# Will this change to a Trainium2 kernel pass its check?

The kernel runs 3 model parts in a row (swinl, fnetl, tinyllama) on the 8 cores of one Trainium2 chip. It is written with Tile and Bass and kept as a source tree under src/, which a build step joins into one file. The check builds it, runs it in the instruction-level simulator with the race detector on, and compares the outputs with a reference. The source before the change passes.

## The change

~~~diff
--- a/src/schedule.py
+++ b/src/schedule.py
@@ -73,7 +73,7 @@
     k.exchange.send("x_got", k.t["x_got"][:], k.t["x_own"][:], k.at["x_own"], rearrange="R (S b) f -> S (R b) f")
     nc.scalar.preload_act_table(ACT.Gelu_apprx_tanh)
     fnetl_loads.channels(k, "sin_d", k.pool_side, k.rank_pool)
-    k.stream.pieces(6, k.at["mix_got2"])
+    k.stream.pieces(7, k.at["mix_got2_sent"], k.at["x_got_sent"])
     consts.one_hot(k, 7)
     tables.spread(k, 2)
     consts.mean8(k, 3)
@@ -95,7 +95,7 @@
     ln_mid.to_channels(k)
     warm(k, 14, 7, hot(k, "w_v"))
     ln_mid.send(k, "d", k.at["h2cg"])
-    k.stream.pieces(2, k.at["h2cg"], k.at["x1_1"], *(k.at[f"mix_got{m}_sent"] for m in range(3)))
+    k.stream.pieces(3, k.at["x1o_sent"], k.at["x1_1"], *(k.at[f"mix_got{m}_sent"] for m in range(3)))
     k.pe.wait(k.at["w_up1"])
     warm(k, 8, 7, hot(k))
     mlp.up(k, "c", (4, 5, 6))
@@ -106,11 +106,11 @@
     warm(k, 2, 0, hot(k))
 def fnetl(k):
     t, both = k.t, (k.dve, k.act)
+    k.stream.pieces(2, *(k.at[f"redc{i}_sent"] for i in range(3)))
     for i in range(3):
         fourier.add(k, i)
     warm(k, 2, 0, hot(k))
     fourier.send_rows(k)
-    k.stream.pieces(1, k.at["redc2"])
     fourier.positions(k, 2, 1, 7, k.dve)
     warm(k, 2, 0, hot(k))
     fourier.channels(k, 2, 0, both)
@@ -123,7 +123,7 @@
     tokens.begin_first(k, 2, 6)
     tokens.add(k, "yf2", 2, 6)
     tokens.first(k, (2,), (6,), (lambda: tokens.begin_first(k, 0, 2), lambda: tokens.begin_first(k, 1, 3)))
-    k.stream.pieces(3, k.at["yf2"])
+    k.stream.pieces(4, k.at["yf2_sent"])
     tokens.send_transposed(k, "xT2", t["x1hi"][:, 2, :], 2, k.at["x1hi2"], 7, k.dve)
     tokens.low_part(k, 2)
     for a in range(2):
@@ -131,7 +131,7 @@
         tokens.add(k, f"yf{a}", a, 2 + a)
     mlp.down(k, "d", 0, 0, (k.act, k.act))
     warm(k, 2, 7, hot(k))
-    k.stream.pieces(4, k.at["xT2"])
+    k.stream.pieces(5, k.at["xT2_sent"])
     tokens.first(k, (0, 1), (2, 3), (lambda: fnetl_mlp.up(k, 2, 3, (4, 5, 0, 1)), tokens.nothing))
     fnetl_mlp.down(k, 2, 2, 4, both)
     fnetl_mlp.send(k, 2)
@@ -139,7 +139,7 @@
         tokens.send_transposed(k, f"xT{a}", t["x1hi"][:, a, :], a, k.at[f"x1hi{a}"], (7, 6)[a], k.dve)
     for a in range(2):
         tokens.low_part(k, a)
-    k.stream.pieces(3, k.at["red2_2"])
+    k.stream.pieces(3, k.at["red2_2_sent"])
     tokens.begin_second(k, 2, 6)
     for i in (1, 2):
         mlp.down(k, "d", i, (0, 4)[i % 2], (k.act, k.act))
@@ -147,7 +147,7 @@
     tokens.add(k, "red2_2", 2, 6)
     tokens.second(k, (2,), (6,), (tokens.nothing, lambda: mlp.critical_rows(k, 2)))
     tokens.send_transposed(k, "z", t["y1o"][:, 2, :], 2, k.at["y1o2"], 7, k.dve)
-    k.stream.until("w_dn3_3", k.at["z"])
+    k.stream.until("w_dn3_3", k.at["z_sent"])
     for i in range(3):
         mlp.send(k, "d", i)
     ln_mid.send(k, "e")
@@ -162,8 +162,7 @@
     fnetl_mlp.down(k, 1, 0, 6, (k.act, k.act))
     fnetl_mlp.send(k, 1)
     mlp.finish(k, "d", 2, ((32, 64), (64, 80)), k.at["y0c0"], k.at["y0c1"])
-    mlp.send_rows(k, k.at["y0d1"])
-    k.pool.wait(k.at["y0c1"])
+    mlp.send_rows(k, "y0cd", 2, 6, k.at["y0c1"], k.at["y0d1"])
     down.pad(k)
     mlp.up(k, "e", (6, 7, 3))
     gate_up.matmuls(k, range(8, 12))
@@ -175,11 +174,11 @@
     tokens.send_rows(k, 2)
     gate_up.matmuls(k, range(12, 16), (1,))
     gate_up.silu(k, 1)
-    gate_up.transpose(k, 0, 4)
+    gate_up.transpose(k, 0, 1)
     for a in range(2):
         tokens.begin_second(k, a, 2 + a)
     down.first_half(k)
-    gate_up.transpose(k, 1, 5)
+    gate_up.transpose(k, 1, 4)
     down.second_half(k)
     for a in range(2):
         tokens.add(k, f"red2_{a}", a, 2 + a)
@@ -189,5 +188,5 @@
     down.finish(k)
     for a in range(2):
         tokens.send_rows(k, a)
-    mlp.send_last_rows(k, k.at["y0e1"])
+    mlp.send_rows(k, "y0e", 0, 2, k.at["y0e1"])
 
--- a/src/stores.py
+++ b/src/stores.py
@@ -1,5 +1,5 @@
 ARRIVALS = {
-    "y0g": ("y0ng", "y0ng_own"),
+    "y0g": ("y0cd",),
     "y0ge": ("y0e",),
     "z_rows": ("y1g2",),
     "y1g": ("y1g0", "y1g1"),
--- a/src/swinl/mlp.py
+++ b/src/swinl/mlp.py
@@ -1,4 +1,3 @@
-from src.common.gather import to_rank0
 from src.common.lanes import copy
 from src.common.types import ACT, OP
 from src.swinl.config import BATCHES, HIDDEN_TILES
@@ -90,9 +89,7 @@
         k.act.wait(k.pe.mark(inst))
         k.at[f"y0c{n}"] = copy(k, k.act, t["y0"][64:128, 384 * n : 384 * n + 384], out[64:128, :])
         k.give([k.at[f"y0c{n}"]], b0 + n)
-def send_rows(k, *after):
-    rows = lambda r: [(k.t["y0g"][16 * r : 16 * r + 16, g - 2, :], k.t["y0"][16 * g : 16 * g + 16, :]) for g in range(2, 8)]
-    to_rank0(k, "y0ng", rows, *after)
-def send_last_rows(k, *after):
-    k.exchange.send("y0e", k.t["y0ge"][:], k.t["y0"][:32, :], *after, repeat="R (g b) c -> S (R b) g c", sizes={"g": 2})
+def send_rows(k, name, g, n, *after):
+    dst = k.t["y0ge"][:] if g == 0 else k.t["y0g"][:, g - 2 : g - 2 + n, :]
+    k.exchange.send(name, dst, k.t["y0"][16 * g : 16 * (g + n), :], *after, repeat="R (g b) c -> S (R b) g c", sizes={"g": n})
 
~~~

## Review

The diff changes the counts and wait marks given to k.stream.pieces and k.stream.until in src/schedule.py, several of them ending in _sent. Where are stream.pieces, the _sent marks, the send names y0ng and y0cd and the tile y0ge defined or used in src/?

~~~text
$ grep -rnE 'stream\.|_sent|def pieces|def until|y0ng|y0cd|y0ge|y0g\b|to_rank0|"y0e"' src
src/swinl/mlp.py:1:from src.common.gather import to_rank0
src/swinl/mlp.py:94:    rows = lambda r: [(k.t["y0g"][16 * r : 16 * r + 16, g - 2, :], k.t["y0"][16 * g : 16 * g + 16, :]) for g in range(2, 8)]
src/swinl/mlp.py:95:    to_rank0(k, "y0ng", rows, *after)
src/swinl/mlp.py:97:    k.exchange.send("y0e", k.t["y0ge"][:], k.t["y0"][:32, :], *after, repeat="R (g b) c -> S (R b) g c", sizes={"g": 2})
src/swinl/plan.py:54:    ("y0g", "out", 0, [128, 6, 768], BF16),
src/swinl/plan.py:55:    ("y0ge", "out", 9216, [128, 2, 768], BF16),
src/schedule.py:44:        k.stream.add(loads)
src/schedule.py:47:    k.stream.until("w_k1")
src/schedule.py:49:    k.stream.until("w_v1")
src/schedule.py:67:    k.stream.until("w_o", k.at["s2"])
src/schedule.py:76:    k.stream.pieces(6, k.at["mix_got2"])
src/schedule.py:98:    k.stream.pieces(2, k.at["h2cg"], k.at["x1_1"], *(k.at[f"mix_got{m}_sent"] for m in range(3)))
src/schedule.py:113:    k.stream.pieces(1, k.at["redc2"])
src/schedule.py:126:    k.stream.pieces(3, k.at["yf2"])
src/schedule.py:134:    k.stream.pieces(4, k.at["xT2"])
src/schedule.py:142:    k.stream.pieces(3, k.at["red2_2"])
src/schedule.py:150:    k.stream.until("w_dn3_3", k.at["z"])
src/common/stream.py:18:    def until(self, last, *after):
src/common/stream.py:22:    def pieces(self, n, *after):
src/common/exchange.py:11:        k.at[name + "_sent"] = sent, k.nc.gpsimd.remote_dma_broadcast_local_sem_inc
src/common/exchange.py:12:        k.sent.append(k.at[name + "_sent"])
src/common/gather.py:7:def to_rank0(k, name, pieces, *after):
src/common/gather.py:8:    got, sent = k.tc.alloc_semaphore(f"{name}_got", fresh=True), k.tc.alloc_semaphore(f"{name}_sent")
src/tinyllama/down.py:23:        lane.wait(m, *(k.at[f"redd{i}_sent"] for i in range(3)))
src/fnetl/mlp.py:33:        lane.wait(last[n], k.at[f"yf{a}_sent"])
src/fnetl/fourier.py:59:        lane.wait(k.at[f"yf_mm{a}_{n}"], k.at["x1o_sent"])
src/stores.py:2:    "y0g": ("y0ng", "y0ng_own"),
src/stores.py:3:    "y0ge": ("y0e",),
src/stores.py:13:        (y0[256:, :].rearrange("(g p) c -> p g c", p=128), t["y0g"][:]),
src/stores.py:16:        (y0[:256, :].rearrange("(g p) c -> p g c", p=128), t["y0ge"][:]),
~~~

The grep placed until and pieces at src/common/stream.py:18 and 22, the _sent marks at src/common/exchange.py:11, and y0g and y0ge at src/swinl/plan.py:54-55. How does the stream choose its engine, place each piece in memory and guard the place against earlier readers?

~~~text
$ cat -n src/common/stream.py | sed -n '1,60p'
1	RING = 3
2	HEAD = 11
3	PIECE = 4096
4	class Stream:
5	    def __init__(self, k):
6	        self.k, self.n, self.queue, self.begun = k, 0, [], []
7	        self.ring = [k.tc.alloc_semaphore(f"load_{i}") for i in range(RING + HEAD)]
8	    def add(self, loads):
9	        for name, dst, src in loads:
10	            rows = dst.shape[1] if len(dst.shape) == 3 else 1
11	            step = rows
12	            while step > 1 and 2 * step * dst.shape[-1] > PIECE:
13	                step = -(-step // 2)
14	            for lo in range(0, rows, step):
15	                hi = min(lo + step, rows)
16	                part = (dst, src) if rows == 1 else (dst[:, lo:hi, :], src[:, lo:hi, :])
17	                self.queue.append((name if hi == rows else None, *part))
18	    def until(self, last, *after):
19	        self.k.sp.wait(*after)
20	        while self.issue() != last:
21	            pass
22	    def pieces(self, n, *after):
23	        self.k.sp.wait(*after)
24	        for _ in range(n):
25	            self.issue()
26	    def issue(self):
27	        k = self.k
28	        name, dst, src = self.queue.pop(0)
29	        i, turn = (RING + self.n, 0) if self.n < HEAD else ((self.n - HEAD) % RING, (self.n - HEAD) // RING)
30	        self.n += 1
31	        if turn:
32	            k.sp.wait((self.ring[i], 16 * turn))
33	        k.nc.sync.dma_start(out=dst, in_=src).then_inc(self.ring[i], 16)
34	        self.begun.append((self.ring[i], 16 * (turn + 1)))
35	        if name:
36	            k.at[name], self.begun = self.begun, []
37	        return name
38	class Side:
39	    def __init__(self, k, lane, name):
40	        self.k, self.lane, self.name, self.n = k, lane, name, 0
41	    def load(self, parts, *after):
42	        sem = self.k.tc.alloc_semaphore(f"{self.name}_{self.n}")
43	        self.n += 1
44	        self.lane.wait(*after)
45	        for dst, src in parts:
46	            self.lane.e.dma_start(out=dst, in_=src).then_inc(sem, 16)
47	        return sem, 16 * len(parts)
~~~

stream.py lines 18-37 show that a piece has the waits of its caller and its ring turn, and that line 33 issues it on nc.sync; placement was not in those lines. What do the _sent and plain marks of exchange.send in src/common/exchange.py, found by the first grep, count, and on which engine are sends issued?

~~~text
$ cat -n src/common/exchange.py | sed -n '1,60p'
1	class Exchange:
2	    def __init__(self, k):
3	        self.k, self.n = k, 0
4	    def send(self, name, dst, src, *after, **form):
5	        k, tc = self.k, self.k.tc
6	        got, sent = tc.alloc_semaphore(f"got_{self.n}", fresh=True), tc.alloc_semaphore(f"sent_{self.n}")
7	        self.n += 1
8	        k.pool.wait(*after)
9	        i = k.nc.gpsimd.remote_dma_broadcast_einops(dst, src, remote_sem=got, local_sem=sent, **form)
10	        k.at[name] = got, i.ins.remote_sem_inc()
11	        k.at[name + "_sent"] = sent, k.nc.gpsimd.remote_dma_broadcast_local_sem_inc
12	        k.sent.append(k.at[name + "_sent"])
~~~

exchange.py lines 8-12 show sends issued on nc.gpsimd after pool waits; the plain mark is the remote semaphore got and _sent is the local semaphore sent, so the two marks count on different semaphores. Which bytes do the streamed weights and the exchanged tiles hold in src/swinl/plan.py, the file the first grep printed?

~~~text
$ cat -n src/swinl/plan.py | sed -n '1,70p'
1	from src.common.types import BF16, F32
2	PLAN = [
3	    ("w_q", "w_in", 0, [128, 6, 384], BF16),
4	    ("w_k", "w_in", 4608, [128, 6, 384], BF16),
5	    ("w_v", "w_in", 9216, [128, 6, 384], BF16),
6	    ("vtab", "w_in", 13824, [128, 3, 480], BF16),
7	    ("w_o", "w_o", 0, [128, 6, 768], BF16),
8	    ("w_up1", "w_mlp1", 0, [128, 6, 384], BF16),
9	    ("w_dn1", "w_mlp1", 4608, [128, 3, 768], BF16),
10	    ("colb", "const", 1152, [128, 48], BF16),
11	    ("rows", "const", 1248, [6, 128], BF16),
12	    ("cols", "const", 1504, [128, 60], F32),
13	    ("b_o", "const", 1760, [1, 768], BF16),
14	    ("b_dn1", "const", 3296, [1, 768], BF16),
15	    ("st1", "const", 4832, [128, 2, 12], F32),
16	    ("mv1", "const", 4928, [128, 2, 4], F32),
17	    ("mx", "const", 4960, [128, 6, 4], F32),
18	    ("rs", "const", 5056, [128, 3, 8], F32),
19	    ("st2", "const", 5152, [128, 12], F32),
20	    ("mv2", "const", 5216, [128, 4], F32),
21	    ("xw", "w_in", 16704, [128, 2, 768], BF16),
22	    ("p", "w_in", 19776, [128, 2, 4, 256], BF16),
23	    ("xn", "w_l3", 0, [128, 2, 768], BF16),
24	    ("hT", "w_l3", 3072, [128, 6, 256], BF16),
25	    ("qT", "w_l3", 6144, [128, 3, 256], BF16),
26	    ("kT", "w_l3", 7680, [128, 3, 256], BF16),
27	    ("v", "w_l3", 9216, [128, 2, 12, 33], BF16),
28	    ("pT", "w_l3", 25088, [128, 4, 8, 128], BF16),
29	    ("mix", "w_l3", 14912, [128, 3, 2, 128], BF16),
30	    ("mix_got", "w_l3", 17984, [128, 3, 2, 128], BF16),
31	    ("mixT", "w_l3", 19520, [128, 2, 3, 4, 32], BF16),
32	    ("x_own", "w_l3", 33280, [128, 768], BF16),
33	    ("x_got", "w_l3", 21056, [128, 768], BF16),
34	    ("b_v", "w_l3", 24128, [1, 384], BF16),
35	    ("x1", "x2", 0, [128, 768], F32),
36	    ("xn2", "x2", 3072, [128, 768], BF16),
37	    ("y0", "x2", 4608, [128, 768], BF16),
38	    ("h2c", "x2", 6144, [128, 6, 48], BF16),
39	    ("h2d", "x2", 6720, [128, 6, 48], BF16),
40	    ("h2e", "x2", 7296, [128, 6, 32], BF16),
41	    ("h2cg", "w_l3", 45056, [128, 8, 6, 48], BF16),
42	    ("hidc", "w_l3", 49664, [128, 3, 3, 128], BF16),
43	    ("partc", "w_l3", 51968, [128, 6, 384], BF16),
44	    ("redc", "w_l3", 56576, [128, 6, 384], BF16),
45	    ("h2dg", "w_in", 0, [128, 8, 6, 48], BF16),
46	    ("hidd", "w_in", 4608, [128, 3, 3, 128], BF16),
47	    ("partd", "w_in", 6912, [128, 3, 768], BF16),
48	    ("redd", "w_in", 11520, [128, 3, 768], BF16),
49	    ("rede", "w_in", 16128, [128, 2, 768], BF16),
50	    ("h2eg", "w_in", 0, [128, 8, 6, 32], BF16),
51	    ("hide", "x2", 21856, [128, 3, 2, 128], BF16),
52	    ("parte", "w_dft", 27648, [128, 2, 768], BF16),
53	    ("x1c", "w_o", 0, [128, 768], BF16),
54	    ("y0g", "out", 0, [128, 6, 768], BF16),
55	    ("y0ge", "out", 9216, [128, 2, 768], BF16),
56	]
~~~

swinl/plan.py lines 23-34 and 41-44 put x_got at 21056, h2cg at 45056, partc at 51968 and redc at 56576 of arena w_l3; y0g and y0ge lie at out 0 and 9216. The name w_dn3_3 of schedule.py:150 suggests a third weight file. Which bytes of w_l3 does src/tinyllama/plan.py give to streamed weights, if it exists like src/tinyllama/down.py?

~~~text
$ cat -n src/tinyllama/plan.py | sed -n '1,60p'
1	from src.common.types import BF16, F32
2	PLAN = [
3	    ("w_gate", "w_l3", 0, [128, 16, 704], BF16),
4	    ("w_up3", "w_l3", 22528, [128, 16, 704], BF16),
5	    ("w_dn3", "w_l3", 45056, [128, 6, 2048], BF16),
6	    ("g_rows", "const", 7168, [16, 128], BF16),
7	    ("g_col", "const", 7424, [128, 16], F32),
8	    ("ms", "const", 7488, [128, 8], F32),
9	    ("rms_own", "w_dft", 32320, [128, 2], F32),
10	    ("rms", "w_dft", 32352, [128, 2], F32),
11	    ("square", "w_dft", 32384, [128, 128], BF16),
12	    ("hT3", "w_dft", 0, [128, 16, 128], BF16),
13	    ("th", "w_dft", 4096, [128, 704], F32),
14	    ("hid3", "w_dft", 6912, [128, 704], BF16),
15	    ("hidT3", "w_in", 4608, [128, 6, 128], BF16),
16	    ("part3", "w_in", 6912, [128, 2048], BF16),
17	    ("y2", "w_in", 21248, [128, 512], BF16),
18	    ("gated", "w_dft", 8704, [128, 704], F32),
19	    ("red3", "x2", 17760, [96, 2048], BF16),
20	    *((f"y2g{n}", "x2", 7680 + 1024 * n, [128, 512], BF16) for n in range(4)),
21	]
~~~

tinyllama/plan.py lines 3-5 put w_gate at 0, w_up3 at 22528 and w_dn3 at 45056 of w_l3, over the w_l3 tiles of swinl/plan.py. In which order and with which row slices are these weights queued, and who else in src/ plans a tile into w_l3?

~~~text
$ grep -rnE 'w_gate|w_up3|w_dn3|"w_l3"|RESIDENT|def loads|def weights' src
src/swinl/plan.py:23:    ("xn", "w_l3", 0, [128, 2, 768], BF16),
src/swinl/plan.py:24:    ("hT", "w_l3", 3072, [128, 6, 256], BF16),
src/swinl/plan.py:25:    ("qT", "w_l3", 6144, [128, 3, 256], BF16),
src/swinl/plan.py:26:    ("kT", "w_l3", 7680, [128, 3, 256], BF16),
src/swinl/plan.py:27:    ("v", "w_l3", 9216, [128, 2, 12, 33], BF16),
src/swinl/plan.py:28:    ("pT", "w_l3", 25088, [128, 4, 8, 128], BF16),
src/swinl/plan.py:29:    ("mix", "w_l3", 14912, [128, 3, 2, 128], BF16),
src/swinl/plan.py:30:    ("mix_got", "w_l3", 17984, [128, 3, 2, 128], BF16),
src/swinl/plan.py:31:    ("mixT", "w_l3", 19520, [128, 2, 3, 4, 32], BF16),
src/swinl/plan.py:32:    ("x_own", "w_l3", 33280, [128, 768], BF16),
src/swinl/plan.py:33:    ("x_got", "w_l3", 21056, [128, 768], BF16),
src/swinl/plan.py:34:    ("b_v", "w_l3", 24128, [1, 384], BF16),
src/swinl/plan.py:41:    ("h2cg", "w_l3", 45056, [128, 8, 6, 48], BF16),
src/swinl/plan.py:42:    ("hidc", "w_l3", 49664, [128, 3, 3, 128], BF16),
src/swinl/plan.py:43:    ("partc", "w_l3", 51968, [128, 6, 384], BF16),
src/swinl/plan.py:44:    ("redc", "w_l3", 56576, [128, 6, 384], BF16),
src/schedule.py:150:    k.stream.until("w_dn3_3", k.at["z"])
src/common/arena.py:9:    "w_l3": 69632,
src/tinyllama/down.py:10:        inst = nc.tensor.matmul(k.arena.bank(BANKS[n]), lhsT=t["hidT3"][:w, m, :], rhs=t["w_dn3"][:w, m, 512 * n : 512 * n + 512], start=m == 0, stop=m == HID_TILES - 1)
src/tinyllama/down.py:14:    k.pe.wait(k.at["hidT3_0"], k.at["w_dn3_0"], k.at["w_dn3_1"])
src/tinyllama/down.py:19:    k.pe.wait(k.at["hidT3_1"], *(k.at[f"w_dn3_{i}"] for i in range(4)))
src/tinyllama/plan.py:3:    ("w_gate", "w_l3", 0, [128, 16, 704], BF16),
src/tinyllama/plan.py:4:    ("w_up3", "w_l3", 22528, [128, 16, 704], BF16),
src/tinyllama/plan.py:5:    ("w_dn3", "w_l3", 45056, [128, 6, 2048], BF16),
src/tinyllama/loads.py:5:        out.append((f"w_dn3_{i}", t["w_dn3"][:, lo:hi, :], tiled(src[128 * lo : 128 * hi, :])))
src/tinyllama/loads.py:6:    return out + [("w_dn3_3", t["w_dn3"][:64, 5, :], src[640:, :])]
src/tinyllama/loads.py:10:        for name, src in (("w_gate", "tinyllama_w_gate"), ("w_up3", "tinyllama_w_up")):
src/tinyllama/gate_up.py:12:        k.pe.wait(k.at[f"hT3_{kt}"], k.at[f"w_gate{kt // 4}"], k.at[f"w_up3{kt // 4}"])
src/tinyllama/gate_up.py:15:            for b, w in zip(BANKS[c], ("w_gate", "w_up3")):
src/shards.py:20:        "tinyllama_w_gate": (None, ALL),
~~~

The grep showed src/tinyllama/loads.py:5-10 building the pieces in slices, and that only src/swinl/plan.py and src/tinyllama/plan.py plan into w_l3. What is the exact order and size of each piece of w_gate, w_up3 and w_dn3?

~~~text
$ cat -n src/tinyllama/loads.py | sed -n '1,40p'
1	from src.swinl.loads import tiled
2	def stream_down(k):
3	    t, src, out = k.t, k.ins["tinyllama_w_down"], []
4	    for i, (lo, hi) in enumerate(((0, 2), (2, 4), (4, 5))):
5	        out.append((f"w_dn3_{i}", t["w_dn3"][:, lo:hi, :], tiled(src[128 * lo : 128 * hi, :])))
6	    return out + [("w_dn3_3", t["w_dn3"][:64, 5, :], src[640:, :])]
7	def stream_gate_up(k):
8	    t, ins, out = k.t, k.ins, []
9	    for i in range(4):
10	        for name, src in (("w_gate", "tinyllama_w_gate"), ("w_up3", "tinyllama_w_up")):
11	            out.append((f"{name}{i}", t[name][:, 4 * i : 4 * i + 4, :], tiled(ins[src][512 * i : 512 * i + 512, :])))
12	    return out
13	def small(k):
14	    k.at["g_rows"] = k.sp_side.load([(k.t["g_rows"][:], k.ins["tinyllama_g_m"].rearrange("(k c) -> k c", c=128))])
~~~

The same grep and the diff point to src/schedule.py for what is issued ahead of each stream call. What is queued before w_gate, and which readers and waits stand around schedule.py:44-113?

~~~text
$ cat -n src/schedule.py | sed -n '34,112p'
34	    nc, t = k.nc, k.t
35	    for loads in (
36	        swinl_loads.stream(k),
37	        swinl_loads.stream_out(k),
38	        swinl_loads.stream_mlp(k),
39	        fnetl_loads.stream_tables(k),
40	        fnetl_loads.stream(k),
41	        tiny_loads.stream_gate_up(k),
42	        tiny_loads.stream_down(k),
43	    ):
44	        k.stream.add(loads)
45	    nc.scalar.preload_act_table(ACT.Exp)
46	    swinl_loads.small(k)
47	    k.stream.until("w_k1")
48	    swinl_loads.tables(k, k.sp_side, 1, 2)
49	    k.stream.until("w_v1")
50	    swinl_loads.small_late(k)
51	    fnetl_loads.small(k)
52	    tiny_loads.small(k)
53	    consts.first(k)
54	    k.pe.wait(k.at["ident"])
55	    warm(k, 46, 7, t["ident"], 128)
56	    ln_in.normalize(k)
57	    ln_in.columns(k)
58	    warm(k, 8, 7, t["ident"], 128)
59	    consts.reversal(k)
60	    k.at["v_ones"] = k.pool.mark(nc.gpsimd.memset(t["v"][:, :, :, 32:33], 1.0))
61	    nc.gpsimd.remote_dma_hostgen_rebase()
62	    ln_in.transposed(k)
63	    consts.windows(k)
64	    consts.small(k, fnetl_config.EPS)
65	    k.rank_pool = nc.gpsimd.partition_id()
66	def second_loads(k):
67	    k.stream.until("w_o", k.at["s2"])
68	    swinl_loads.block(k, k.rank_pool, k.at["s2"])
69	    fnetl_loads.channels(k, "cos_d", k.pool_side, k.rank_pool)
70	def swinl(k):
71	    nc = k.nc
72	    attention.run(k, lambda: second_loads(k))
73	    k.exchange.send("x_got", k.t["x_got"][:], k.t["x_own"][:], k.at["x_own"], rearrange="R (S b) f -> S (R b) f")
74	    nc.scalar.preload_act_table(ACT.Gelu_apprx_tanh)
75	    fnetl_loads.channels(k, "sin_d", k.pool_side, k.rank_pool)
76	    k.stream.pieces(6, k.at["mix_got2"])
77	    consts.one_hot(k, 7)
78	    tables.spread(k, 2)
79	    consts.mean8(k, 3)
80	    inputs.gain(k, 7)
81	    oproj.begin(k)
82	    warm(k, 10, 6, hot(k, "w_v"))
83	    mix.transpose(k, 0, 4)
84	    ln_in.more_columns(k)
85	    mix.transpose(k, 1, 5)
86	    oproj.add(k, 0)
87	    mix.transpose(k, 2, 3)
88	    oproj.add(k, 1)
89	    oproj.residual(k)
90	    oproj.add(k, 2)
91	    warm(k, 4, 7, hot(k, "w_v"))
92	    ln_mid.normalize(k)
93	    ln_mid.transposed(k)
94	    ln_mid.send(k, "c")
95	    ln_mid.to_channels(k)
96	    warm(k, 14, 7, hot(k, "w_v"))
97	    ln_mid.send(k, "d", k.at["h2cg"])
98	    k.stream.pieces(2, k.at["h2cg"], k.at["x1_1"], *(k.at[f"mix_got{m}_sent"] for m in range(3)))
99	    k.pe.wait(k.at["w_up1"])
100	    warm(k, 8, 7, hot(k))
101	    mlp.up(k, "c", (4, 5, 6))
102	    mlp.down_channels(k, (0, 1, 7))
103	    fourier.begin(k)
104	    mlp.up(k, "d", (4, 5, 6))
105	    tables.transpose(k, (0, 1, 7))
106	    warm(k, 2, 0, hot(k))
107	def fnetl(k):
108	    t, both = k.t, (k.dve, k.act)
109	    for i in range(3):
110	        fourier.add(k, i)
111	    warm(k, 2, 0, hot(k))
112	    fourier.send_rows(k)
~~~

The loads of tinyllama/loads.py:9-11 and stream.py:12-14 give two pieces per gate or up slice, alternating; schedule.py:35-43 queues stream_mlp, stream_tables and fnetl's stream ahead of them, with sizes not yet shown. How many pieces are those, and where do they lie?

~~~text
$ grep -rnE 'def stream|tiled\(|append\(\(|return \[|"w_(mlp[0-9]*|dft|o|fn[a-z0-9]*)", [0-9]+|"(x1o|x1hi|partc|tab[a-z]*)"' src
src/swinl/ln_mid.py:59:    k.exchange.send("x1o", t["x1o"][:], t["x1c"][80:128, :], k.at["x1c0"], k.at["x1c1"], rearrange="R (a b) (S c) -> S (R b) a c", sizes={"a": 3, "S": 8})
src/swinl/mlp.py:56:        done.append(copy(k, lane, t["partc"][:, j, :], out))
src/swinl/mlp.py:59:            dst, src = (t[name][:, j - 1 : j + 1, :].rearrange("p k r -> p (k r)") for name in ("redc", "partc"))
src/swinl/plan.py:7:    ("w_o", "w_o", 0, [128, 6, 768], BF16),
src/swinl/plan.py:8:    ("w_up1", "w_mlp1", 0, [128, 6, 384], BF16),
src/swinl/plan.py:9:    ("w_dn1", "w_mlp1", 4608, [128, 3, 768], BF16),
src/swinl/plan.py:43:    ("partc", "w_l3", 51968, [128, 6, 384], BF16),
src/swinl/plan.py:52:    ("parte", "w_dft", 27648, [128, 2, 768], BF16),
src/swinl/plan.py:53:    ("x1c", "w_o", 0, [128, 768], BF16),
src/swinl/loads.py:5:def tiled(src):
src/swinl/loads.py:7:def stream(k):
src/swinl/loads.py:13:            out.append((f"w_{n}{m}", t["w_" + n][:, :, c], runs(ins["swinl_w_" + n])[:, :, c]))
src/swinl/loads.py:15:def stream_out(k):
src/swinl/loads.py:16:    return [("w_o", k.t["w_o"][:], tiled(k.ins["swinl_w_o"]))]
src/swinl/loads.py:17:def stream_mlp(k):
src/swinl/loads.py:19:    return [("w_up1", t["w_up1"][:], runs(ins["swinl_w_up"])), ("w_dn1", t["w_dn1"][:], runs(ins["swinl_w_down"]))]
src/swinl/loads.py:29:    rows.append((t["b_v"][:], ins["swinl_b_v"][:].unsqueeze(0)))
src/schedule.py:127:    tokens.send_transposed(k, "xT2", t["x1hi"][:, 2, :], 2, k.at["x1hi2"], 7, k.dve)
src/schedule.py:139:        tokens.send_transposed(k, f"xT{a}", t["x1hi"][:, a, :], a, k.at[f"x1hi{a}"], (7, 6)[a], k.dve)
src/common/arena.py:34:        return [n for n, (a, b) in self.span.items() if n != name and a < hi and lo < b]
src/common/stream.py:17:                self.queue.append((name if hi == rows else None, *part))
src/common/stream.py:34:        self.begun.append((self.ring[i], 16 * (turn + 1)))
src/common/gather.py:25:    k.sent.append((sent, 16 * n))
src/tinyllama/plan.py:9:    ("rms_own", "w_dft", 32320, [128, 2], F32),
src/tinyllama/plan.py:10:    ("rms", "w_dft", 32352, [128, 2], F32),
src/tinyllama/plan.py:11:    ("square", "w_dft", 32384, [128, 128], BF16),
src/tinyllama/plan.py:12:    ("hT3", "w_dft", 0, [128, 16, 128], BF16),
src/tinyllama/plan.py:13:    ("th", "w_dft", 4096, [128, 704], F32),
src/tinyllama/plan.py:14:    ("hid3", "w_dft", 6912, [128, 704], BF16),
src/tinyllama/plan.py:18:    ("gated", "w_dft", 8704, [128, 704], F32),
src/tinyllama/loads.py:2:def stream_down(k):
src/tinyllama/loads.py:5:        out.append((f"w_dn3_{i}", t["w_dn3"][:, lo:hi, :], tiled(src[128 * lo : 128 * hi, :])))
src/tinyllama/loads.py:7:def stream_gate_up(k):
src/tinyllama/loads.py:11:            out.append((f"{name}{i}", t[name][:, 4 * i : 4 * i + 4, :], tiled(ins[src][512 * i : 512 * i + 512, :])))
src/build.py:80:            self.edits.append((line, col, old, new))
src/build.py:89:            self.edits.append((n.lineno, n.col_offset, n.end_col_offset, new))
src/build.py:103:                        self.edits.append((a.lineno, a.col_offset, a.end_col_offset, f"{a.name} as {self.prefix}{short}"))
src/build.py:105:                        self.edits.append((a.lineno, a.col_offset, a.end_col_offset, f"{a.name}, {short} as {self.prefix}{short}"))
src/build.py:108:            self.edits.append((n.lineno, n.col_offset, n.end_col_offset, "global " + ", ".join(self.prefix + x for x in n.names)))
src/build.py:152:        return [x.decode() for x in lines]
(70 lines in all)
~~~

That list was cut short of its 70 lines: swinl/loads.py:19 queues w_up1 and w_dn1, which stream.py:12-14 split into two pieces each, but fnetl's loads were not shown. How many pieces do stream_tables and stream, named at schedule.py:39-40, add before w_gate?

~~~text
$ cat -n src/fnetl/loads.py | sed -n '1,50p'
1	import concourse.bass as bass
2	from src.fnetl.config import NORM_ROWS
3	from src.swinl.loads import runs, tiled
4	def stream_tables(k):
5	    return [(name, k.t["t_rows"][:, j], tiled(k.ins["fnetl_" + name])) for j, name in enumerate(("cos_t", "sin_t"))]
6	def stream(k):
7	    return [("w_up2", k.t["w_up2"][:], tiled(k.ins["fnetl_w_m0up"])), ("w_dn2", k.t["w_dn2"][:], runs(k.ins["fnetl_w_m0down"]))]
8	def channels(k, name, side, rank):
9	    i = ("cos_d", "sin_d").index(name)
10	    rows = lambda j: k.ins["fnetl_" + name][bass.ds(rank * 16 + 128 * j, 16), :]
11	    k.at[name] = side.load([(k.t["cs"][16 * j : 16 * j + 16, i, :], rows(j)) for j in range(8)])
12	def small(k):
13	    names = ["fnetl_" + n for n in (*NORM_ROWS, "b_m0down")]
14	    parts = [(k.t["rows2"][:, i, :], k.ins[n].rearrange("(h c) -> h c", c=128)) for i, n in enumerate(names)]
15	    parts.append((k.t["b_up2b"][:], k.ins["fnetl_b_m0up"].rearrange("(p k) -> p k", p=128)))
16	    k.at["rows2"] = k.sp_side.load(parts)
~~~

fnetl/loads.py:4-7 shows four loads, cos_t and sin_t in t_rows, w_up2 and w_dn2, but not their shapes. From the diff and plans: where do t_rows, w_up2 and w_dn2 lie, who shares arena out with y0g, which banks do gate_up and down use, and which sends define the _sent marks?

~~~text
$ grep -rnE '\("(t_rows|w_up2|w_dn2)"|"out", [0-9]|^BANKS|exchange\.send\(|arena\.take\(.*4|"w_mlp2", [0-9]|t_rows"' src
src/swinl/mix.py:13:    k.exchange.send(f"mix_got{m}", t["mix_got"][:, m], t["mix"][:, m], k.at[f"mix{m}"], rearrange="R (S b) i c -> S (R b) i c")
src/swinl/ln_mid.py:48:        k.exchange.send(f"h2{batch}g{i}", out, src[:, lo:hi, :].rearrange("p k c -> p (k c)"), ready, *after, repeat="R p c -> S p R c")
src/swinl/ln_mid.py:59:    k.exchange.send("x1o", t["x1o"][:], t["x1c"][80:128, :], k.at["x1c0"], k.at["x1c1"], rearrange="R (a b) (S c) -> S (R b) a c", sizes={"a": 3, "S": 8})
src/swinl/mlp.py:60:            k.exchange.send(f"redc{j // 2}", dst, src, done[-2:], rearrange="R (S b) f -> S (R b) f")
src/swinl/mlp.py:63:    k.exchange.send(f"red{batch}{i}", dst, src, k.at[f"part{batch}{i}"], *after, rearrange="R (S b) f -> S (R b) f")
src/swinl/mlp.py:97:    k.exchange.send("y0e", k.t["y0ge"][:], k.t["y0"][:32, :], *after, repeat="R (g b) c -> S (R b) g c", sizes={"g": 2})
src/swinl/plan.py:54:    ("y0g", "out", 0, [128, 6, 768], BF16),
src/swinl/plan.py:55:    ("y0ge", "out", 9216, [128, 2, 768], BF16),
src/schedule.py:73:    k.exchange.send("x_got", k.t["x_got"][:], k.t["x_own"][:], k.at["x_own"], rearrange="R (S b) f -> S (R b) f")
src/tinyllama/down.py:4:BANKS = (6, 7, 0, 1)
src/tinyllama/down.py:27:        k.exchange.send(f"red3_{n}", t["red3"][:, c], t["part3"][32:, c], done, rearrange="R (S b) f -> S (R b) f")
src/tinyllama/down.py:42:        k.exchange.send(f"y2g_{n}", t[f"y2g{n}"][32:, :], t["y2"][32 * n : 32 * n + 12, :], done, repeat="R b f -> S (R b) f")
src/tinyllama/inputs.py:38:    k.exchange.send("rms", t["rms"][:], own[:16, :], m, repeat="R b f -> S (R b) f")
src/tinyllama/gate_up.py:4:BANKS = ((0, 1), (4, 5))
src/fnetl/tokens.py:79:    k.exchange.send(name, t["xT"][:, a], t["xTo"][:, a, :], done, repeat="R p f -> S p R f")
src/fnetl/tokens.py:82:    k.exchange.send(f"y1g{a}", dst, k.t["y1o"][:, a, :], k.at[f"y1o{a}"], *after, repeat="R (h b) c -> S (R b) h c", sizes={"h": 8})
src/fnetl/tables.py:11:                inst = nc.tensor.transpose(pt[:, j, 128 * i : 128 * i + 128], t["t_rows"][:, j, i, 128 * a : 128 * a + 128], t["ident"][:])
src/fnetl/mlp.py:39:    k.exchange.send(f"red2_{a}", t["red2"][:, a, :], t["part2"][:, a, :], k.at[f"part2_{a}"], *after, rearrange="R (S b) f -> S (R b) f")
src/fnetl/plan.py:5:    ("t_rows", "w_dft", 8704, [128, 2, 3, 384], BF16),
src/fnetl/plan.py:7:    ("w_up2", "w_mlp2", 0, [128, 8, 512], BF16),
src/fnetl/plan.py:8:    ("w_dn2", "w_mlp2", 8192, [128, 4, 1024], BF16),
src/fnetl/plan.py:28:    ("y1g", "out", 12288, [128, 2, 1024], BF16),
src/fnetl/plan.py:29:    ("z_rows", "out", 16384, [128, 1024], BF16),
src/fnetl/loads.py:5:    return [(name, k.t["t_rows"][:, j], tiled(k.ins["fnetl_" + name])) for j, name in enumerate(("cos_t", "sin_t"))]
src/fnetl/loads.py:7:    return [("w_up2", k.t["w_up2"][:], tiled(k.ins["fnetl_w_m0up"])), ("w_dn2", k.t["w_dn2"][:], runs(k.ins["fnetl_w_m0down"]))]
src/fnetl/fourier.py:35:    k.exchange.send("xrow", k.t["xrow"][:], k.t["xs"][:], k.at["xs"], rearrange="R (S b) a c -> S b a R c")
src/fnetl/fourier.py:65:    k.exchange.send(f"yf{a}", t["red2"][:, a, :], t["part2"][:, a, :], k.at[f"yf_part{a}"], *after, rearrange="R (S b) f -> S (R b) f")
~~~

From the printed shapes, w_up2 and w_dn2 make two pieces each in w_mlp2, so 4+2+4=10 pieces stand between w_o and w_gate; out holds y0g, y0ge, y1g and z_rows apart. Hazards: w_l3 overwrites, bank 1 or 4 reuse, queue blocking. Which lines read x_got, x_own, mix_got and redc, behind which waits, and where do gate_up and mlp.down stand?

~~~text
$ grep -rnE 'redc|x_got|x_own|mix_got|hidc|gate_up\.[mst]|mlp\.down\(|def (take|give)' src
src/swinl/mix.py:13:    k.exchange.send(f"mix_got{m}", t["mix_got"][:, m], t["mix"][:, m], k.at[f"mix{m}"], rearrange="R (S b) i c -> S (R b) i c")
src/swinl/mix.py:17:    k.pe.wait(k.at[f"mix_got{m}"])
src/swinl/mix.py:20:        inst = nc.tensor.transpose(pt[:, i, :], t["mix_got"][:, m, i, :], t["ident"][:])
src/swinl/mlp.py:46:    k.pe.wait(k.at["w_dn1"], *(k.at[f"hidc{m}"] for m in range(HIDDEN_TILES)))
src/swinl/mlp.py:53:            inst = nc.tensor.matmul(out, lhsT=t["w_dn1"][:, m, 128 * j : 128 * j + 128], rhs=t["hidc"][:, m].rearrange("p a r -> p (a r)"), start=m == 0, stop=m == 2)
src/swinl/mlp.py:59:            dst, src = (t[name][:, j - 1 : j + 1, :].rearrange("p k r -> p (k r)") for name in ("redc", "partc"))
src/swinl/mlp.py:60:            k.exchange.send(f"redc{j // 2}", dst, src, done[-2:], rearrange="R (S b) f -> S (R b) f")
src/swinl/plan.py:30:    ("mix_got", "w_l3", 17984, [128, 3, 2, 128], BF16),
src/swinl/plan.py:32:    ("x_own", "w_l3", 33280, [128, 768], BF16),
src/swinl/plan.py:33:    ("x_got", "w_l3", 21056, [128, 768], BF16),
src/swinl/plan.py:42:    ("hidc", "w_l3", 49664, [128, 3, 3, 128], BF16),
src/swinl/plan.py:44:    ("redc", "w_l3", 56576, [128, 6, 384], BF16),
src/swinl/loads.py:34:    k.at["x_own"] = k.pool_side.load([(k.t["x_own"][:], k.ins["swinl_x"][bass.ds((rank % 2) * 128, 128), :])], *after)
src/swinl/oproj.py:23:    k.pe.wait(k.at["x_got"])
src/swinl/oproj.py:25:        nc.tensor.matmul(k.arena.bank(n)[:, :384], lhsT=t["ident"][:], rhs=t["x_got"][:, 384 * n : 384 * n + 384], start=False, stop=False)
src/schedule.py:73:    k.exchange.send("x_got", k.t["x_got"][:], k.t["x_own"][:], k.at["x_own"], rearrange="R (S b) f -> S (R b) f")
src/schedule.py:76:    k.stream.pieces(6, k.at["mix_got2"])
src/schedule.py:98:    k.stream.pieces(2, k.at["h2cg"], k.at["x1_1"], *(k.at[f"mix_got{m}_sent"] for m in range(3)))
src/schedule.py:113:    k.stream.pieces(1, k.at["redc2"])
src/schedule.py:132:    mlp.down(k, "d", 0, 0, (k.act, k.act))
src/schedule.py:136:    fnetl_mlp.down(k, 2, 2, 4, both)
src/schedule.py:145:        mlp.down(k, "d", i, (0, 4)[i % 2], (k.act, k.act))
src/schedule.py:158:    fnetl_mlp.down(k, 0, 0, 4, (k.act, k.act))
src/schedule.py:161:    gate_up.matmuls(k, range(8))
src/schedule.py:162:    fnetl_mlp.down(k, 1, 0, 6, (k.act, k.act))
src/schedule.py:169:    gate_up.matmuls(k, range(8, 12))
src/schedule.py:170:    gate_up.matmuls(k, range(12, 16), (0,))
src/schedule.py:171:    gate_up.silu(k, 0)
src/schedule.py:173:        mlp.down(k, "e", i, (2, 6)[i], (k.dve, k.act))
src/schedule.py:176:    gate_up.matmuls(k, range(12, 16), (1,))
src/schedule.py:177:    gate_up.silu(k, 1)
src/schedule.py:178:    gate_up.transpose(k, 0, 4)
src/schedule.py:182:    gate_up.transpose(k, 1, 5)
src/common/kernel.py:19:    def take(self, *banks):
src/common/kernel.py:22:    def give(self, marks, *banks):
src/fnetl/fourier.py:16:    k.pe.wait(k.at[f"redc{i}"])
src/fnetl/fourier.py:24:            inst = nc.tensor.matmul(out, lhsT=t["redc"][:, j, 128 * a : 128 * a + 128], rhs=sel, start=False, stop=True, skip_group_check=True)
~~~

The grep answered the reader question: x_got, mix_got and redc are read on PE after their arrival marks (oproj.py:23-25, mix.py:17-20, fourier.py:16-24), and mlp.down for e is passed 2 and 6 as its bank argument. Kernel.take and give, the y0 copies of batch d and hT3 copies were not read. Does the changed kernel pass the check?

## Verdict

1. The change moves stream pieces earlier, replaces arrival waits by local _sent marks, sends y0cd by broadcast and moves transpose banks.
2. Pieces: w_up1 2, w_dn1 2, tables 2, w_up2 2, w_dn2 2, so 10 stand between w_o and w_gate. The new calls end at 7, 10, 12, 16, 21, 24; pieces 7 to 10 lie in w_mlp2.
3. Pieces 11 and 12 (w_l3 0-5632, xn and hT) follow three redc_sent marks, later than attention. Pieces 18 and 21 cover x_own (33280-34816), whose send the x_got_sent wait closes; the mix sends are closed by mix_got_sent.
4. _sent is another semaphore than the plain mark's got. x_got, mix_got and redc are awaited by PE before reading (oproj.py:23, mix.py:17, fourier.py:16). x_got and mix_got meet pieces 13, 23 and 24, after yf2_sent or red2_2_sent; h2cg, partc and redc meet w_dn3 after z_sent. These marks likely follow those reads through data; partc also has redc_sent.
5. Queue: redc sends stand before the moved wait, and the other sends precede their waits, so a cycle is unlikely.
6. y0cd has the same row map, waits y0c1 and y0d1, and out 0-9216 is unshared. Whether y0d1 covers y0d0 was not read.
7. Bank 1 holds gate_up chunk 0, bank 4 chunk 1; each transpose likely follows its silu. down uses 6, 7, 0, 1 after hidT3_0. take and give stay unread.
8. The heaviest risk, w_l3 reuse, likely comes out ordered.

Forecast: passes.

## The check

~~~text
tile_stack_swinl_fnetl_tinyllama.py: 36 modules, 1510 lines
Relative error of output 0 in the simulator: 4.289e-03
Relative error of output 1 in the simulator: 5.455e-03
Relative error of output 2 in the simulator: 6.889e-03
1 passed
~~~

## What the pass rests on

The check printed 1 passed, so the question is answered: the changed kernel passes. Whether y0d1 covers y0d0 was left unread in the y0cd send that the diff makes. Which lanes in src/swinl/mlp.py write the y0 rows of batches c and d, and which marks do they leave?

~~~text
$ cat -n src/swinl/mlp.py | sed -n '56,96p'
56	        k.give(done[-1:], b)
57	        if j % 2:
58	            dst, src = (t[name][:, j - 1 : j + 1, :].rearrange("p k r -> p (k r)") for name in ("redc", "partc"))
59	            k.exchange.send(f"redc{j // 2}", dst, src, done[-2:], rearrange="R (S b) f -> S (R b) f")
60	def send(k, batch, i, *after):
61	    dst, src = (k.t[name + batch][:, i, :] for name in ("red", "part"))
62	    k.exchange.send(f"red{batch}{i}", dst, src, k.at[f"part{batch}{i}"], *after, rearrange="R (S b) f -> S (R b) f")
63	def finish(k, batch, b0, rows, *after):
64	    nc, t = k.nc, k.t
65	    lo, hi = BATCHES[batch]
66	    k.take(b0, b0 + 1)
67	    for n in range(2):
68	        c, out = slice(384 * n, 384 * n + 384), k.arena.bank(b0 + n)[:, :384]
69	        nc.tensor.matmul(out, lhsT=t["ones"][:], rhs=t["b_dn1"][:, c], start=True, stop=False)
70	        for g in range(lo, hi):
71	            k.pe.wait(k.at[f"red{batch}{g - lo}"])
72	            at = 128 - 16 * g
73	            inst = nc.tensor.matmul(out, lhsT=t["wsel"][:, at : at + 128], rhs=t["red" + batch][:, g - lo, c], start=False, stop=g == hi - 1)
74	        k.dve.wait(k.pe.mark(inst), k.at["x1s1"], *after)
75	        for r0, r1 in rows:
76	            done = k.dve.mark(nc.vector.tensor_tensor(out=t["y0"][r0:r1, c], in0=out[r0:r1, :], in1=t["x1"][r0:r1, c], op=OP.add))
77	        k.give([done], b0 + n)
78	        k.at[f"y0{batch}{n}"] = done
79	def critical_rows(k, b0):
80	    nc, t = k.nc, k.t
81	    k.take(b0, b0 + 1)
82	    k.pe.wait(k.at["xrow"], k.at["consts"])
83	    for n in range(2):
84	        out = k.arena.bank(b0 + n)[:, :384]
85	        for a in range(3):
86	            at = 128 - 16 * (5 + a)
87	            x = t["xrow"][:, a].rearrange("b r (j c) -> b j r c", c=16)[:, 3 * n : 3 * n + 3]
88	            inst = nc.tensor.matmul(out, lhsT=t["wsel"][:16, at : at + 128], rhs=x, start=a == 0, stop=a == 2)
89	        k.act.wait(k.pe.mark(inst))
90	        k.at[f"y0c{n}"] = copy(k, k.act, t["y0"][64:128, 384 * n : 384 * n + 384], out[64:128, :])
91	        k.give([k.at[f"y0c{n}"]], b0 + n)
92	def send_rows(k, name, g, n, *after):
93	    dst = k.t["y0ge"][:] if g == 0 else k.t["y0g"][:, g - 2 : g - 2 + n, :]
94	    k.exchange.send(name, dst, k.t["y0"][16 * g : 16 * (g + n), :], *after, repeat="R (g b) c -> S (R b) g c", sizes={"g": n})
~~~

The diff puts the y0cd send between mlp.finish for d and down.pad in src/schedule.py, and the earlier grep showed only fragments there. What stands on the Pool queue ahead of that send in schedule.py, and which calls come after it?

~~~text
$ cat -n src/schedule.py | sed -n '140,192p'
140	    for a in range(2):
141	        tokens.low_part(k, a)
142	    k.stream.pieces(3, k.at["red2_2_sent"])
143	    tokens.begin_second(k, 2, 6)
144	    for i in (1, 2):
145	        mlp.down(k, "d", i, (0, 4)[i % 2], (k.act, k.act))
146	    warm(k, 8, 7, hot(k))
147	    tokens.add(k, "red2_2", 2, 6)
148	    tokens.second(k, (2,), (6,), (tokens.nothing, lambda: mlp.critical_rows(k, 2)))
149	    tokens.send_transposed(k, "z", t["y1o"][:, 2, :], 2, k.at["y1o2"], 7, k.dve)
150	    k.stream.until("w_dn3_3", k.at["z_sent"])
151	    for i in range(3):
152	        mlp.send(k, "d", i)
153	    ln_mid.send(k, "e")
154	    inputs.squares(k)
155	    fnetl_mlp.up(k, 0, 2, (2, 3))
156	    inputs.scale(k, 6)
157	    inputs.transposed(k)
158	    fnetl_mlp.down(k, 0, 0, 4, (k.act, k.act))
159	    fnetl_mlp.send(k, 0)
160	def tinyllama(k):
161	    gate_up.matmuls(k, range(8))
162	    fnetl_mlp.down(k, 1, 0, 6, (k.act, k.act))
163	    fnetl_mlp.send(k, 1)
164	    mlp.finish(k, "d", 2, ((32, 64), (64, 80)), k.at["y0c0"], k.at["y0c1"])
165	    mlp.send_rows(k, "y0cd", 2, 6, k.at["y0c1"], k.at["y0d1"])
166	    down.pad(k)
167	    mlp.up(k, "e", (6, 7, 3))
168	    gate_up.matmuls(k, range(8, 12))
169	    gate_up.matmuls(k, range(12, 16), (0,))
170	    gate_up.silu(k, 0)
171	    for i in range(2):
172	        mlp.down(k, "e", i, (2, 6)[i], (k.dve, k.act))
173	        mlp.send(k, "e", i)
174	    tokens.send_rows(k, 2)
175	    gate_up.matmuls(k, range(12, 16), (1,))
176	    gate_up.silu(k, 1)
177	    gate_up.transpose(k, 0, 1)
178	    for a in range(2):
179	        tokens.begin_second(k, a, 2 + a)
180	    down.first_half(k)
181	    gate_up.transpose(k, 1, 4)
182	    down.second_half(k)
183	    for a in range(2):
184	        tokens.add(k, f"red2_{a}", a, 2 + a)
185	    tokens.second(k, (0, 1), (2, 3))
186	    mlp.finish(k, "e", 0, ((0, 32),))
187	    k.rank, k.rank_act = k.nc.sync.partition_id(), k.nc.scalar.partition_id()
188	    down.finish(k)
189	    for a in range(2):
190	        tokens.send_rows(k, a)
191	    mlp.send_rows(k, "y0e", 0, 2, k.at["y0e1"])
~~~

At mlp.py:74-78, batch d is written by DVE after y0c0 and y0c1, and y0d1 marks the last write; schedule.py:163-166 shows fnetl_mlp.send(k, 1) before the y0cd send. Does src/common/kernel.py, named by the earlier grep for take and give, add any order beyond the listed marks?

~~~text
$ cat -n src/common/kernel.py | sed -n '1,60p'
1	from src.common.arena import Arena
2	from src.common.exchange import Exchange
3	from src.common.lanes import Lane
4	from src.common.stream import Side, Stream
5	class Kernel:
6	    def __init__(self, tc, ins):
7	        self.tc, self.nc, self.ins = tc, tc.nc, ins
8	        nc = tc.nc
9	        self.pe, self.act, self.dve = Lane(tc, nc.tensor, "pe"), Lane(tc, nc.scalar, "act"), Lane(tc, nc.vector, "dve")
10	        self.pool, self.sp = Lane(tc, nc.gpsimd, "pool"), Lane(tc, nc.sync, "sp")
11	        self.arena = Arena(nc)
12	        self.t, self.at, self.sent = {}, {}, []
13	        self.bank_free = {b: () for b in range(8)}
14	        self.stream, self.exchange = Stream(self), Exchange(self)
15	        self.act_side, self.pool_side, self.sp_side = Side(self, self.act, "aside"), Side(self, self.pool, "pside"), Side(self, self.sp, "sside")
16	    def put(self, plan):
17	        for name, zone, offset, shape, dtype in plan:
18	            self.t[name] = self.arena.put(name, zone, offset, shape, dtype)
19	    def take(self, *banks):
20	        for b in banks:
21	            self.pe.wait(*self.bank_free[b])
22	    def give(self, marks, *banks):
23	        for b in banks:
24	            self.bank_free[b] = tuple(marks)
25	    def close(self, done, early):
26	        for sem, n in self.sent:
27	            self.pool.wait((sem, n))
28	        self.pool.mark(self.nc.gpsimd.memset(self.t["tiny"][:, 2:3], 0.0))
29	        early = dict(early)
30	        for name in list(early):
31	            for other in self.arena.aliases(name):
32	                early.setdefault(other, early[name])
33	        rest = [self.arena.psum[:]] + [t[:] for n, t in self.t.items() if n not in early]
34	        for lane in (self.pe, self.act, self.dve, self.pool):
35	            done[lane.sem, lane.n] = list(rest)
36	        for name, marks in early.items():
37	            for sem, n in marks:
38	                done.setdefault((sem, n), []).append(self.t[name][:])
~~~

The y0cd send of mlp.py:94 goes through Exchange.send, whose Pool wait stands at exchange.py:8, and rows 32 to 80 of y0 are the part written by batch d. Which lines in src/ write or read tile y0, and which bytes does it hold in arena x2?

~~~text
$ grep -rnE 't\["y0"\]|"x2", [0-9]|def wait|wait_inc|wait_ge|nc\.gpsimd\.memset' src
src/swinl/mlp.py:76:            done = k.dve.mark(nc.vector.tensor_tensor(out=t["y0"][r0:r1, c], in0=out[r0:r1, :], in1=t["x1"][r0:r1, c], op=OP.add))
src/swinl/mlp.py:90:        k.at[f"y0c{n}"] = copy(k, k.act, t["y0"][64:128, 384 * n : 384 * n + 384], out[64:128, :])
src/swinl/mlp.py:94:    k.exchange.send(name, dst, k.t["y0"][16 * g : 16 * (g + n), :], *after, repeat="R (g b) c -> S (R b) g c", sizes={"g": n})
src/swinl/plan.py:35:    ("x1", "x2", 0, [128, 768], F32),
src/swinl/plan.py:36:    ("xn2", "x2", 3072, [128, 768], BF16),
src/swinl/plan.py:37:    ("y0", "x2", 4608, [128, 768], BF16),
src/swinl/plan.py:38:    ("h2c", "x2", 6144, [128, 6, 48], BF16),
src/swinl/plan.py:39:    ("h2d", "x2", 6720, [128, 6, 48], BF16),
src/swinl/plan.py:40:    ("h2e", "x2", 7296, [128, 6, 32], BF16),
src/swinl/plan.py:51:    ("hide", "x2", 21856, [128, 3, 2, 128], BF16),
src/schedule.py:60:    k.at["v_ones"] = k.pool.mark(nc.gpsimd.memset(t["v"][:, :, :, 32:33], 1.0))
src/common/lanes.py:8:    def wait(self, *marks):
src/common/lanes.py:15:                self.e.wait_ge(sem, n)
src/common/consts.py:13:    ("mod16", "x2", 16896, [16, 128], BF16),
src/common/consts.py:14:    ("mod12", "x2", 17152, [12, 96], BF16),
src/common/consts.py:15:    ("blk8", "x2", 17408, [8, 128], BF16),
src/common/kernel.py:28:        self.pool.mark(self.nc.gpsimd.memset(self.t["tiny"][:, 2:3], 0.0))
src/tinyllama/down.py:30:        k.at["y2g_zero"] = k.pool.mark(k.nc.gpsimd.memset(k.t[f"y2g{n}"][:32, :], 0.0))
src/tinyllama/plan.py:19:    ("red3", "x2", 17760, [96, 2048], BF16),
src/tinyllama/plan.py:20:    *((f"y2g{n}", "x2", 7680 + 1024 * n, [128, 512], BF16) for n in range(4)),
src/fnetl/plan.py:6:    ("rows2", "x2", 14848, [8, 5, 128], BF16),
src/fnetl/plan.py:9:    ("gains", "x2", 13824, [128, 4, 128], BF16),
src/fnetl/plan.py:15:    ("xrow", "x2", 7680, [16, 3, 8, 128], BF16),
~~~

The grep answered it: y0 is written by the DVE add of mlp.py:76 and the ACT copy at line 90, read by the send at line 94, and owns x2 bytes 4608 to 6144. Kernel.py:19-24 adds no order for Pool. Does the y0cd send fail once the y0d1 mark is taken from its wait?

At schedule.py:165 the mark y0d1 makes Pool wait until DVE has written batch d into y0 rows 32 to 80 (mlp.py:74-78), the last of four adds, before the y0cd broadcast reads rows 32 to 128. Since DVE waits for y0c0 and y0c1 first, y0d1 covers both batches. Without it, Pool waits for the ACT copy y0c1, which precedes those adds, so the send can read rows 32 to 64 before they hold data, with nothing ordering read and write.

~~~diff
--- a/src/schedule.py
+++ b/src/schedule.py
@@ -162,7 +162,7 @@
     fnetl_mlp.down(k, 1, 0, 6, (k.act, k.act))
     fnetl_mlp.send(k, 1)
     mlp.finish(k, "d", 2, ((32, 64), (64, 80)), k.at["y0c0"], k.at["y0c1"])
-    mlp.send_rows(k, "y0cd", 2, 6, k.at["y0c1"], k.at["y0d1"])
+    mlp.send_rows(k, "y0cd", 2, 6, k.at["y0c1"])
     down.pad(k)
     mlp.up(k, "e", (6, 7, 3))
     gate_up.matmuls(k, range(8, 12))
~~~

The build should succeed and the run should stop at the y0cd send: likely a bad read of uninitialized y0 rows, otherwise a RaceCondition between the broadcast's read and the DVE add to y0.

~~~text
tile_stack_swinl_fnetl_tinyllama.py: 36 modules, 1510 lines
E   concourse.bass_interp.WorkerFailure: Worker process crashed during simulation: 1 (exit code 1), 2 (exit code 1), 4 (exit code 1), 5 (exit code 1), 6 (exit code 1), 8 (exit code 1)
E   Worker 1 raised RuntimeError: Attempt to read data for sbuf tensor timed_kernel/y0_141 (id: 54) accessed memory that's partially uninitialized [len(self.mem_ids) = 120]
E   caused by RuntimeError: in instruction I-1758: OpDebugInfo(OpDebugInfoData { op_name: None, tensorizer_id: None, filename: Some("tile_stack_swinl_fnetl_tinyllama.py"), lineno: Some(54), bass_funcname: Some("common_exchange__Exchange.send"), kernel_name: Some("test_tile_stack_swinl_fnetl_tinyllama:timed_kernel"), 
E   (The other workers' errors are in this exception's `raised`, and on stderr.)
1 failed
~~~

## Why

In src/schedule.py the changed kernel's y0cd send is given y0c1 and y0d1 as marks for Pool to wait on. In src/swinl/mlp.py, finish makes DVE wait for y0c0 and y0c1 before it adds batch d into y0 rows 32 to 80, and y0d1 marks the last of those adds. The changed kernel passed; with y0d1 alone removed, worker 1 stopped in Exchange.send on a read of partially uninitialized y0. The runs do not isolate the rest: the new _sent marks, the earlier pieces over w_l3 tiles such as xn and x_own, and the moved transpose banks passed together. In the source before the change and in the version that passed, the send of y0 rows 32 to 128 was given the mark y0d1; without that mark, the changed kernel's run failed on a read of y0.

Read before the verdict: src/common/stream.py:1-60, src/common/exchange.py:1-60, src/swinl/plan.py:1-70, src/tinyllama/plan.py:1-60, src/tinyllama/loads.py:1-40, src/schedule.py:34-112, src/fnetl/loads.py:1-50.
